# Will this change to a Trainium2 kernel pass its check?

The kernel runs 3 model parts in a row (vith, minicpm2, bitnet) on the 8 cores of one Trainium2 chip. It is written with Tile and Bass and kept as a source tree under src/, which a build step joins into one file. The check builds it, runs it in the instruction-level simulator with the race detector on, and compares the outputs with a reference. The source before the change passes.

## The change

~~~diff
--- a/src/schedule.py
+++ b/src/schedule.py
@@ -27,12 +27,12 @@
 def _vith(k, stream):
     k.stage = "v_qkv"
     weave(k, "v_qkv0", v_qkv.run(k, V0), (stream.beside(6), 0, 1))
-    weave(k, "v_qkv1", v_qkv.run(k, V1), (stream.beside(6), 0, 1))
+    weave(k, "v_qkv1", v_qkv.run(k, V1), (stream.beside(5), 0, 1))
     weave(k, "m_tables", m_tables.turn(k))
     weave(k, "b_tables", b_tables.build(k))
     k.stage = "v_attn"
     mixed = {}
-    weave(k, "v_attn", v_attention.run(k, mixed), (stream.beside(8, 2), 0, 1), (warm(k, banks.SUM, 10, 1), 0, 1), (by(3, v_oproj.run(k, V0, mixed=mixed)), 7, 1))
+    weave(k, "v_attn", v_attention.run(k, mixed), (stream.beside(10), 0, 1), (warm(k, banks.SUM, 10, 1), 0, 1), (by(3, v_oproj.run(k, V0, mixed=mixed)), 7, 1))
     v_oproj.share(k, V0)
     weave(k, "v_oproj1", v_oproj.run(k, V1, banks=banks.HIGH))
     v_oproj.share(k, V1)
@@ -42,11 +42,11 @@
     weave(k, "v_norm1", b_cache.turns(k, keys), (v_norms.second(k, V1), 2, 1), (m_mlp.clear(k), 7, 1))
     v_norms.share(k, V1)
     k.stage = "v_mlp"
-    weave(k, "v_up0", v_mlp.up(k, V0), (stream.beside(6), 0, 1))
-    weave(k, "v_down0", v_mlp.down(k, V0), (stream.beside(5), 0, 1))
+    weave(k, "v_up0", v_mlp.up(k, V0), (stream.beside(3), 0, 1))
+    weave(k, "v_down0", v_mlp.down(k, V0))
     v_oproj.share(k, V0)
     weave(k, "v_up1", v_mlp.up(k, V1, banks=banks.HIGH[:2]))
-    weave(k, "v_down1", v_mlp.down(k, V1, every=5), (_v0_to_m(k), 1, 1), (stream.beside(4), 0, 1))
+    weave(k, "v_down1", v_mlp.down(k, V1, every=5), (_v0_to_m(k), 1, 1), (stream.beside(3), 0, 1))
     m_norms.share(k, A)
     m_norms.share(k, B)
     v_oproj.share(k, V1)
@@ -70,12 +70,12 @@
     m_norms.share(k, A)
     weave(k, "v_rows1", v_output.turn(k, V1, banks.TURNS))
     v_output.store(k, V1)
-    weave(k, "m_gatea", m_mlp.gate_up(k, A, every=12, lag=1), (m_attention.run(k, B, (2,)), 0, 1), (stream.beside(5), 0, 1))
+    weave(k, "m_gatea", m_mlp.gate_up(k, A, every=12, lag=1), (m_attention.run(k, B, (2,)), 0, 1), (stream.beside(6, 2), 0, 1))
     weave(k, "m_downa", m_mlp.down(k, A))
     m_oproj.share(k, A)
     weave(k, "m_oprojb", m_oproj.run(k, B, banks=banks.HIGH))
     m_oproj.share(k, B)
-    weave(k, "m_qkvc", m_qkv.run(k, C))
+    weave(k, "m_qkvc", m_qkv.run(k, C), (stream.beside(5, 2), 0, 1))
     k.stage = "m_c"
     weave(k, "b_first", _a_to_bitnet(k), (warm(k, 0, 2, 2), 0, 1))
     b_norms.share(k)
@@ -85,10 +85,10 @@
     yield from b_norms.first(k, k.dve.count)
 def _bitnet(k, stream):
     k.stage = "b_attn"
-    weave(k, "b_qkv", b_qkv.run(k), (stream.beside(5, 3, "dve"), 0, 1), (b_norms.keep_input(k), 0, 1))
+    weave(k, "b_qkv", b_qkv.run(k), (b_norms.keep_input(k), 0, 1))
     b_qkv.share(k)
     b_norms.slices(k)
-    weave(k, "m_attnc1", m_attention.run(k, C, (1,)), (warm(k, 0, 4, 2), 0, 1))
+    weave(k, "m_attnc1", m_attention.run(k, C, (1,)), (stream.beside(6, 2), 0, 1), (warm(k, 0, 4, 2), 0, 1))
     m_output.store(k, A)
     weave(k, "b_rope", b_rope.run(k), (warm(k, 3, 2, 2), 0, 1))
     weave(k, "m_norm2b", m_norms.second(k, B), (warm(k, 0, 2, 2), 0, 1))
~~~

## Review

The change moves and resizes stream.beside side jobs in src/schedule.py: fewer pieces within v_mlp, new ones beside m_qkvc and m_attnc1, none beside b_qkv. Where is the stream defined, and which lines call beside?

~~~text
$ grep -rnE 'beside|stream' src
src/main.py:6:from src.common.stream import Stream
src/minicpm2/plan.py:3:from src.common.stream import Load
src/schedule.py:9:def _start(k, stream):
src/schedule.py:14:    stream.now(3)
src/schedule.py:27:def _vith(k, stream):
src/schedule.py:29:    weave(k, "v_qkv0", v_qkv.run(k, V0), (stream.beside(6), 0, 1))
src/schedule.py:30:    weave(k, "v_qkv1", v_qkv.run(k, V1), (stream.beside(6), 0, 1))
src/schedule.py:35:    weave(k, "v_attn", v_attention.run(k, mixed), (stream.beside(8, 2), 0, 1), (warm(k, banks.SUM, 10, 1), 0, 1), (by(3, v_oproj.run(k, V0, mixed=mixed)), 7, 1))
src/schedule.py:45:    weave(k, "v_up0", v_mlp.up(k, V0), (stream.beside(6), 0, 1))
src/schedule.py:46:    weave(k, "v_down0", v_mlp.down(k, V0), (stream.beside(5), 0, 1))
src/schedule.py:49:    weave(k, "v_down1", v_mlp.down(k, V1, every=5), (_v0_to_m(k), 1, 1), (stream.beside(4), 0, 1))
src/schedule.py:60:def _minicpm2(k, stream):
src/schedule.py:63:    weave(k, "m_attna", m_attention.run(k, A), (m_qkv.run(k, B), 0, 1), (stream.beside(8, 2), 0, 1), (v_output.turn(k, V0, (2, 2)), 0, 1))
src/schedule.py:73:    weave(k, "m_gatea", m_mlp.gate_up(k, A, every=12, lag=1), (m_attention.run(k, B, (2,)), 0, 1), (stream.beside(5), 0, 1))
src/schedule.py:86:def _bitnet(k, stream):
src/schedule.py:88:    weave(k, "b_qkv", b_qkv.run(k), (stream.beside(5, 3, "dve"), 0, 1), (b_norms.keep_input(k), 0, 1))
src/schedule.py:100:    weave(k, "m_attnc2", m_attention.run(k, C, (2,)), (m_mlp.gate_up(k, B, 0, 2, every=12), 0, 1), (stream.beside(10, 4), 3, 1))
src/schedule.py:114:    weave(k, "b_gate", b_mlp.gate(k), (stream.beside(8, 4, "dve"), 0, 1))
src/schedule.py:132:def run(k, stream):
src/schedule.py:134:    _start(k, stream)
src/schedule.py:135:    _vith(k, stream)
src/schedule.py:136:    _minicpm2(k, stream)
src/schedule.py:137:    _bitnet(k, stream)
src/common/stream.py:39:    def beside(self, count, each=1, behind="pe"):
src/vith/plan.py:3:from src.common.stream import Load
src/bitnet/plan.py:3:from src.common.stream import Load
~~~

The grep shows that Stream is in src/common/stream.py. How does Stream.beside place loads, and what do each and behind do?

~~~text
$ cat -n src/common/stream.py | sed -n '1,80p'
1	from src.common.section import section
2	RING = 6
3	class Load:
4	    def __init__(self, name, src, stage, view=lambda t: t[:], cut=1):
5	        self.name, self.src, self.stage, self.view, self.cut = name, src, stage, view, cut
6	    def pieces(self):
7	        return [(self, i) for i in range(self.cut)]
8	    def operands(self, k, i):
9	        dst, src = self.view(k.sb[self.name]), self.src(k)
10	        if self.cut == 1:
11	            return dst, src
12	        n = dst.shape[1]
13	        lo, hi = i * n // self.cut, (i + 1) * n // self.cut
14	        return dst[:, lo:hi], src[:, lo:hi]
15	class Stream:
16	    def __init__(self, k, loads, stages):
17	        self.k, self.stages = k, stages
18	        self.queue = [piece for load in loads for piece in load.pieces()]
19	        self.issued, self.counts = 0, {}
20	        self.ring = [k.tc.alloc_semaphore(f"load{i}") for i in range(RING)]
21	    def _issue(self):
22	        k, (load, i) = self.k, self.queue.pop(0)
23	        assert self.stages.index(load.stage) <= self.stages.index(k.stage), f"{load.name} is not due in {k.stage}"
24	        if self.counts.get("section") is not k.done:
25	            self.counts = {"section": k.done}
26	        slot = self.issued % RING
27	        sem, before = self.ring[slot], self.counts.get(slot, 0)
28	        if before:
29	            k.nc.sync.wait_ge(sem, before)
30	        dst, src = load.operands(k, i)
31	        k.nc.sync.dma_start(dst, src).then_inc(sem, 16)
32	        self.counts[slot] = before + 16
33	        k.done.setdefault((sem, before + 16), []).append(k.sb[load.name][:])
34	        self.issued += 1
35	    def now(self, count):
36	        for _ in range(count):
37	            with section(self.k, f"load_{self.issued}"):
38	                self._issue()
39	    def beside(self, count, each=1, behind="pe"):
40	        k = self.k
41	        line = getattr(k, behind)
42	        while not line.count:
43	            yield
44	        while count > 0:
45	            k.nc.sync.wait_ge(line.sem, line.count)
46	            for _ in range(min(each, count)):
47	                self._issue()
48	            count -= each
49	            yield
~~~

The diff shows the edited weave calls with just a few lines around them, and the grep shows _bitnet at src/schedule.py line 86. How do lines 80 to the end run _bitnet?

~~~text
$ cat -n src/schedule.py | sed -n '80,150p'
80	    weave(k, "b_first", _a_to_bitnet(k), (warm(k, 0, 2, 2), 0, 1))
81	    b_norms.share(k)
82	    weave(k, "m_attnc0", m_attention.run(k, C, (0,)), (m_output.turn(k, A, (1, 2)), 0, 1), (warm(k, 0, 4, 2), 0, 1))
83	def _a_to_bitnet(k):
84	    yield from m_output.finish(k, A)
85	    yield from b_norms.first(k, k.dve.count)
86	def _bitnet(k, stream):
87	    k.stage = "b_attn"
88	    weave(k, "b_qkv", b_qkv.run(k), (stream.beside(5, 3, "dve"), 0, 1), (b_norms.keep_input(k), 0, 1))
89	    b_qkv.share(k)
90	    b_norms.slices(k)
91	    weave(k, "m_attnc1", m_attention.run(k, C, (1,)), (warm(k, 0, 4, 2), 0, 1))
92	    m_output.store(k, A)
93	    weave(k, "b_rope", b_rope.run(k), (warm(k, 3, 2, 2), 0, 1))
94	    weave(k, "m_norm2b", m_norms.second(k, B), (warm(k, 0, 2, 2), 0, 1))
95	    m_norms.share(k, B)
96	    weave(k, "b_scores", b_scores.run(k, banks.B_KEYS, banks.B_ROWS, banks.B_BACK), (warm(k, 0, 2, 2), 0, 1))
97	    weave(k, "b_mix", b_mix.run(k))
98	    b_mix.share(k)
99	    k.stage = "b_oproj"
100	    weave(k, "m_attnc2", m_attention.run(k, C, (2,)), (m_mlp.gate_up(k, B, 0, 2, every=12), 0, 1), (stream.beside(10, 4), 3, 1))
101	    weave(k, "m_oprojc", m_oproj.run(k, C, banks=banks.WIDE))
102	    m_oproj.share(k, C)
103	    weave(k, "b_oproj", b_oproj.run(k))
104	    b_oproj.share(k)
105	    weave(k, "m_gateb1", m_mlp.gate_up(k, B, 2, 4, every=12))
106	    weave(k, "m_downb", m_mlp.down(k, B, banks=banks.WIDE))
107	    m_oproj.share(k, B)
108	    k.stage = "b_mlp"
109	    weave(k, "b_norm2", b_norms.second(k), (warm(k, 0, 2, 2), 0, 1))
110	    b_norms.share(k)
111	    weave(k, "m_norm2c", m_norms.second(k, C), (warm(k, 0, 2, 2), 0, 1))
112	    m_norms.share(k, C)
113	    weave(k, "warm_b_gate", warm(k, 3, 1, 8))
114	    weave(k, "b_gate", b_mlp.gate(k), (stream.beside(8, 4, "dve"), 0, 1))
115	    weave(k, "m_finb", m_output.finish(k, B))
116	    weave(k, "b_up", b_mlp.up(k), (m_output.turn(k, B, (2, 7)), 1, 1))
117	    b_mlp.share(k)
118	    m_output.store(k, B)
119	    v_output.to_dram(k)
120	    m_output.to_dram(k, A, B)
121	    k.stage = "tail"
122	    weave(k, "m_gatec", m_mlp.gate_up(k, C, every=12))
123	    for first in (True, False):
124	        weave(k, f"m_downc{first}", m_mlp.down(k, C, banks=(0, 1, 3), half=first))
125	        m_mlp.share_half(k, C, first)
126	    weave(k, "b_down", b_down.run(k))
127	    b_down.store(k)
128	    for first in (True, False):
129	        weave(k, f"m_finc{first}", m_output.finish(k, C, half=first))
130	        weave(k, f"m_rowsc{first}", m_output.turn(k, C, banks.TURNS, half=first))
131	        m_output.store_last(k, C, half=first)
132	def run(k, stream):
133	    k.stage = "start"
134	    _start(k, stream)
135	    _vith(k, stream)
136	    _minicpm2(k, stream)
137	    _bitnet(k, stream)
~~~

The grep shows src/main.py line 6 imports Stream. Which loads does src/main.py give it, and in which order?

~~~text
$ cat -n src/main.py | sed -n '1,80p'
1	from src.bitnet import plan as bitnet
2	from src.common import consts, exchange, norm, vectors
3	from src.common.arena import Arena
4	from src.common.hw import BF16
5	from src.common.kernel import Kernel
6	from src.common.stream import Stream
7	from src.minicpm2 import plan as minicpm2
8	from src.schedule import STAGES, run
9	from src.vith import plan as vith
10	RECEIVERS = ("v_hall", "v_rs", "m_hall", "m_rs", "b_hall", "b_mine", "b_xs", "b_hidall", "b_outall", "m_rowsall")
11	def input_shard_spec():
12	    return {**vith.SHARDS, **minicpm2.SHARDS, **bitnet.SHARDS}
13	def tile_stack_vith_minicpm2_bitnet_kernel(tc, ins, outs):
14	    nc = tc.nc
15	    arena = Arena(nc, consts.ENTRIES + vectors.ENTRIES + norm.ENTRIES + vith.ENTRIES + minicpm2.ENTRIES + bitnet.ENTRIES, STAGES)
16	    k = Kernel(tc, ins, outs, arena)
17	    k.dram = {"v_out": nc.dram_tensor("v_out", [512, 1280], BF16, addr_space="Shared"), "m_out": nc.dram_tensor("m_out", [512, 1536], BF16, addr_space="Shared")}
18	    receivers = [name for name in arena.sb if name.startswith(RECEIVERS)]
19	    with tc.manual_schedule(), exchange.opened(k, [*receivers, *k.dram.values()]):
20	        run(k, Stream(k, vith.LOADS + bitnet.KEYS + minicpm2.LOADS + bitnet.LOADS, STAGES))
~~~

The grep shows src/minicpm2/plan.py line 3 imports Load. Which minicpm2 weights are loaded?

~~~text
$ cat -n src/minicpm2/plan.py | sed -n '1,80p'
1	from src.common.hw import BF16, CORES, F32, MESH, TOKENS
2	from src.common.parts import THIRDS
3	from src.common.stream import Load
4	from src.minicpm2.config import DIM, HEADS, HIDDEN, HID_TILES, PART_TILES, TILES, WIDTH
5	SHARDS = {
6	    **{f"minicpm2_w_{n}": (None, MESH) for n in ("q", "k", "v", "gate", "up")},
7	    **{f"minicpm2_w_{n}": (MESH, None) for n in ("o", "down")},
8	}
9	PARTS = (HEADS + 2) * DIM
10	ENTRIES = [
11	    ("m_wqkv", (128, TILES, PARTS), BF16, "v_qkv", "m_c"),
12	    ("m_wo01", (128, WIDTH), BF16, "v_attn", "b_mlp"),
13	    ("m_wo2", (128, WIDTH), BF16, "v_attn", "b_mlp"),
14	    ("m_wgate", (128, TILES, HIDDEN), BF16, "v_attn", "tail"),
15	    ("m_wup", (128, TILES, HIDDEN), BF16, "v_attn", "tail"),
16	    ("m_wdown", (128, HID_TILES, WIDTH), BF16, "v_attn", "tail"),
17	    ("m_turn", (128, 128), BF16, "start", "m_c"),
18	    ("m_scale", (128, 2), F32, "start", "m_c"),
19	    ("m_trig", (128, 2, 4, 128), BF16, "start", "v_qkv"),
20	    ("m_cos", (128, TOKENS), BF16, "start", "m_c"),
21	    ("m_sin", (128, TOKENS), BF16, "start", "m_c"),
22	    ("m_raw", (128, 2, 256), BF16, "m_ab", "m_c"),
23	    ("m_t1", (128, 2, 256), F32, "m_ab", "m_c"),
24	    ("m_t2", (128, 2, 256), F32, "m_ab", "m_c"),
25	    ("m_vt", (DIM, TOKENS), BF16, "m_ab", "m_c"),
26	    ("m_q01", (128, TOKENS), BF16, "m_ab", "b_oproj"),
27	    ("m_kq", (128, TOKENS), BF16, "m_ab", "b_oproj"),
28	    ("m_k2", (128, TOKENS), BF16, "m_ab", "b_oproj"),
29	    ("m_v", (128, 5, DIM), BF16, "m_ab", "b_oproj"),
30	    ("m_p", (128, 3, TOKENS), BF16, "v_qkv", "b_oproj"),
31	    ("m_stat", (128, 6, 4), F32, "m_ab", "b_oproj"),
32	    ("m_rowsall", (32, CORES, WIDTH), BF16, "tail", "end"),
33	    ("m_rowsa", (12, WIDTH), BF16, "m_c", "end"),
34	    ("rows0", (32, WIDTH), BF16, "m_ab", "end"),
35	    ("rows1", (32, WIDTH), BF16, "m_ab", "end"),
36	    ("rows2", (32, WIDTH // 2), BF16, "tail", "end"),
37	    ("m_gate", (128, 512), F32, "m_ab", "tail"),
38	]
39	_LIVES = {
40	    "a": (("m_ab", "m_ab"), "m_ab", ("m_ab", "m_ab"), "m_c"),
41	    "b": (("m_ab", "m_ab"), "m_ab", ("b_attn", "b_oproj"), "b_mlp"),
42	    "c": (("m_c", "b_attn"), "b_oproj", ("b_mlp", "tail"), "tail"),
43	}
44	for _p in THIRDS:
45	    _n, _w = _p.name, _p.width
46	    _attn, _oproj, _mlp, _out = _LIVES[_n]
47	    ENTRIES += [
48	        (f"m_x{_n}", (128, TILES, _w), F32, "m_ab", _out),
49	        (f"m_h{_n}", (128, TILES, _w), BF16, "m_ab" if _n == "c" else "v_mlp", _mlp[0]),
50	        (f"m_hall{_n}", (128, CORES, TILES * _w), BF16, "v_mlp", _mlp[1]),
51	        (f"m_pt{_n}", (128, HEADS, max(PART_TILES[_n]) + 1, _p.count), BF16, *_attn),
52	        (f"m_mix01{_n}", (128, _p.count), BF16, _attn[0], _oproj),
53	        (f"m_mix2{_n}", (128, _p.count), BF16, _attn[0], _oproj),
54	        (f"m_part{_n}", (128, CORES, TILES * _w), BF16, _oproj, _out),
55	        (f"m_rs{_n}", (128, CORES, TILES * _w), BF16, {"a": "v_mlp", "b": "v_mlp", "c": "b_attn"}[_n], _out),
56	        (f"m_hid{_n}", (128, HID_TILES, _p.count), BF16, *_mlp),
57	        (f"m_y{_n}", (128, TILES, _w), BF16, "b_mlp" if _n == "b" else _out, "end"),
58	    ]
59	def _tiles(name, p=128, cols=slice(None)):
60	    return lambda k: k.ins[name][:, cols].rearrange("(t p) m -> p t m", p=p)
61	def _part(lo, hi):
62	    return lambda t: t[:, :, lo:hi]
63	LOADS = [
64	    Load("m_wqkv", _tiles("minicpm2_w_q", cols=slice(0, 128)), "v_qkv", _part(0, 128)),
65	    Load("m_wqkv", _tiles("minicpm2_w_k"), "v_qkv", _part(128, 192)),
66	    Load("m_wqkv", _tiles("minicpm2_w_q", cols=slice(128, 192)), "v_qkv", _part(192, 256)),
67	    Load("m_wqkv", _tiles("minicpm2_w_v"), "v_qkv", _part(256, 320)),
68	    Load("m_wo01", lambda k: k.ins["minicpm2_w_o"][0:128, :], "v_attn"),
69	    Load("m_wo2", lambda k: k.ins["minicpm2_w_o"][128:192, :], "v_attn", lambda t: t[0:64, :]),
70	    Load("m_wgate", _tiles("minicpm2_w_gate"), "v_attn", cut=4),
71	    Load("m_wup", _tiles("minicpm2_w_up"), "v_attn", cut=4),
72	    Load("m_wdown", lambda k: k.ins["minicpm2_w_down"][0:384, :].rearrange("(t p) m -> p t m", p=128), "v_attn", lambda t: t[:, 0:3, :], cut=3),
73	    Load("m_wdown", lambda k: k.ins["minicpm2_w_down"][384:480, :], "v_attn", lambda t: t[32:128, 3, :]),
74	]
~~~

The grep shows src/vith/plan.py line 3 imports Load. Which vith weights are loaded?

~~~text
$ cat -n src/vith/plan.py | sed -n '1,80p'
1	from src.common.hw import BF16, CORES, F32, MESH, OWN, TOKENS
2	from src.common.parts import HALVES, V0
3	from src.common.stream import Load
4	from src.vith.config import DIM, HEADS, HIDDEN, HID_TILES, MINE, TILES, WIDTH
5	SHARDS = {
6	    **{f"vith_w_{n}": (None, MESH) for n in ("q", "k", "v", "up")},
7	    **{f"vith_b_{n}": (MESH,) for n in ("q", "k", "v", "up")},
8	    "vith_w_o": (MESH, None),
9	    "vith_w_down": (MESH, None),
10	}
11	ENTRIES = [
12	    ("v_wq", (128, TILES, MINE), BF16, "start", "v_qkv"),
13	    ("v_wk", (128, TILES, MINE), BF16, "start", "v_qkv"),
14	    ("v_wv", (128, TILES, MINE), BF16, "start", "v_qkv"),
15	    ("v_wo", (DIM, HEADS, WIDTH), BF16, "start", "v_attn"),
16	    ("v_wup", (128, TILES, HIDDEN), BF16, "start", "v_mlp"),
17	    ("v_wdown", (128, HID_TILES, WIDTH), BF16, "start", "v_mlp"),
18	    ("v_ga", (128, TILES), BF16, "start", "start"),
19	    ("v_ba", (128, TILES), BF16, "start", "start"),
20	    ("v_xtok", (OWN, WIDTH), BF16, "start", "start"),
21	    ("v_xperm", (128, TILES, OWN), BF16, "start", "start"),
22	    ("v_q", (DIM, HEADS, TOKENS), BF16, "v_qkv", "v_attn"),
23	    ("v_k", (DIM, HEADS, TOKENS), BF16, "v_qkv", "v_attn"),
24	    ("v_vt", (DIM, HEADS, TOKENS), BF16, "v_qkv", "v_qkv"),
25	    ("v_v", (128, 4, MINE), BF16, "v_qkv", "v_attn"),
26	    ("v_p", (128, 3, TOKENS), BF16, "v_attn", "v_attn"),
27	    ("v_stat", (128, 8, 4), F32, "v_attn", "v_attn"),
28	]
29	for _p in HALVES:
30	    _n, _w = _p.name, _p.width
31	    ENTRIES += [
32	        (f"v_x{_n}", (128, TILES, _w), F32, "start", "m_ab"),
33	        (f"v_h{_n}", (128, TILES, _w), BF16, "start", "v_mlp"),
34	        (f"v_x16{_n}", (128, TILES, _w), BF16, "v_attn", "v_mlp"),
35	        (f"v_hall{_n}", (128, CORES, TILES * _w), BF16, "start", "v_mlp"),
36	        (f"v_pt{_n}", (128, HEADS, 4, _p.count), BF16, "v_attn", "v_attn"),
37	        (f"v_mix{_n}", (DIM, HEADS, _p.count), BF16, "v_attn", "v_attn"),
38	        (f"v_part{_n}", (128, CORES, TILES * _w), BF16, "v_attn", "v_mlp" if _p is V0 else "m_ab"),
39	        (f"v_rs{_n}", (128, CORES, TILES * _w), BF16, "start", "v_mlp" if _p is V0 else "m_ab"),
40	        (f"v_hid{_n}", (128, HID_TILES, _p.count), BF16, "v_mlp", "v_mlp"),
41	        (f"v_y{_n}", (128, TILES, _w), BF16, "v_mlp", "m_ab"),
42	    ]
43	def _rows(name, p=128):
44	    return lambda k: k.ins[name][:, :].rearrange("(t p) m -> p t m", p=p)
45	def _perm(name):
46	    return lambda k: k.ins[name][:, :].rearrange("(p t) m -> p t m", t=TILES)
47	LOADS = [
48	    Load("v_wv", _perm("vith_w_v"), "start"),
49	    Load("v_wq", _perm("vith_w_q"), "start"),
50	    Load("v_wk", _perm("vith_w_k"), "start"),
51	    Load("v_wo", _rows("vith_w_o", DIM), "start"),
52	    Load("v_wup", _rows("vith_w_up"), "start", cut=5),
53	    Load("v_wdown", _rows("vith_w_down"), "start", cut=5),
54	]
~~~

The grep shows src/bitnet/plan.py line 3 imports Load. Which bitnet weights are loaded?

~~~text
$ cat -n src/bitnet/plan.py | sed -n '1,80p'
1	from src.bitnet.config import COLS, DIM, HALF, HEADS, HID, HIDDEN, HID_TILES, KV, KV_COLS, MINE, OUT_COLS, PAIRS, PAST, Q_COLS, QKV, SEQS, TILES, WIDTH
2	from src.common.hw import BF16, CORES, F32, MESH
3	from src.common.stream import Load
4	SHARDS = {
5	    **{f"bitnet_w_{n}": (None, MESH) for n in ("q", "k", "v", "o", "gate", "up", "down")},
6	    "bitnet_k_past": (MESH, None, None, None),
7	    "bitnet_v_past": (MESH, None, None, None),
8	}
9	ENTRIES = [
10	    ("b_kraw", (128, PAIRS, DIM), BF16, "v_qkv", "v_mlp"),
11	    ("b_kt", (128, PAIRS, PAST), BF16, "v_attn", "b_attn"),
12	    ("b_v", (128, PAIRS, DIM), BF16, "m_ab", "b_attn"),
13	    ("b_wqkv", (128, TILES, QKV), BF16, "m_ab", "b_attn"),
14	    ("b_wo", (128, TILES, OUT_COLS), BF16, "b_attn", "b_oproj"),
15	    ("b_wgate", (128, TILES, HIDDEN), BF16, "b_oproj", "tail"),
16	    ("b_wup", (128, TILES, HIDDEN), BF16, "b_oproj", "tail"),
17	    ("b_wdown", (HID, CORES * HID_TILES, OUT_COLS), BF16, "b_mlp", "end"),
18	    ("b_trig", (128, 2), BF16, "start", "v_qkv"),
19	    ("b_sgn", (128, 2), F32, "start", "v_qkv"),
20	    ("b_rot", (128, 128), BF16, "start", "b_attn"),
21	    ("b_x", (128, TILES, MINE), F32, "m_c", "tail"),
22	    ("b_h", (128, TILES, MINE), BF16, "m_c", "tail"),
23	    ("b_hall", (128, CORES, TILES * MINE), BF16, "m_ab", "tail"),
24	    ("b_ht", (128, TILES, SEQS), BF16, "b_attn", "tail"),
25	    ("b_xtok", (MINE, WIDTH), BF16, "m_c", "b_attn"),
26	    ("b_xs", (SEQS, OUT_COLS), BF16, "m_ab", "tail"),
27	    ("b_x1s", (SEQS, OUT_COLS), F32, "b_oproj", "end"),
28	    ("b_qkv", (SEQS, QKV), BF16, "b_attn", "b_attn"),
29	    ("b_mine", (MINE, CORES * QKV), BF16, "m_c", "b_mlp"),
30	    ("b_t", (128, QKV * CORES // DIM, MINE), BF16, "b_attn", "b_attn"),
31	    ("b_q", (128, HEADS, MINE), BF16, "b_attn", "b_attn"),
32	    ("b_k", (128, KV, MINE), F32, "b_attn", "b_attn"),
33	    ("b_prod", (128, COLS), F32, "b_attn", "b_attn"),
34	    ("b_st", (128, COLS), F32, "b_attn", "b_attn"),
35	    ("b_p", (HALF, 2, PAST + 2), BF16, "b_attn", "b_attn"),
36	    ("b_stat", (HALF, 8), F32, "b_attn", "b_attn"),
37	    ("b_pt", (128, COLS), BF16, "b_attn", "b_attn"),
38	    ("b_pn", (1, COLS), BF16, "b_attn", "b_attn"),
39	    ("b_mnew", (128, COLS), F32, "b_attn", "b_attn"),
40	    ("b_mix", (128, HEADS, MINE), BF16, "b_attn", "b_oproj"),
41	    ("b_y", (SEQS, OUT_COLS), BF16, "b_oproj", "b_oproj"),
42	    ("b_relu", (SEQS, HIDDEN), F32, "b_mlp", "tail"),
43	    ("b_hid", (SEQS, HIDDEN), BF16, "b_mlp", "tail"),
44	    ("b_hidt", (HID, HID_TILES * SEQS), BF16, "b_mlp", "end"),
45	    ("b_hidall", (HID, CORES, HID_TILES * SEQS), BF16, "b_mlp", "end"),
46	    ("b_out", (SEQS, OUT_COLS), BF16, "b_mlp", "end"),
47	    ("b_outall", (SEQS, CORES, OUT_COLS), BF16, "b_mlp", "end"),
48	]
49	def _tiles(name, p=128):
50	    return lambda k: k.ins[name][:, :].rearrange("(t p) m -> p t m", p=p)
51	def _part(lo, hi):
52	    return lambda t: t[:, :, lo:hi]
53	def _pairs(name):
54	    return lambda k: k.ins[name][:, :, :, :].rearrange("b h s e -> s (b h) e")
55	KV_END = Q_COLS + KV_COLS
56	KEYS = [Load("b_kraw", _pairs("bitnet_k_past"), "v_qkv", cut=6)]
57	LOADS = [
58	    Load("b_wqkv", _tiles("bitnet_w_q"), "m_ab", _part(0, Q_COLS), cut=5),
59	    Load("b_wqkv", _tiles("bitnet_w_k"), "m_ab", _part(Q_COLS, KV_END)),
60	    Load("b_wqkv", _tiles("bitnet_w_v"), "m_ab", _part(KV_END, QKV)),
61	    Load("b_v", _pairs("bitnet_v_past"), "m_ab", cut=6),
62	    Load("b_wo", _tiles("bitnet_w_o"), "b_attn", cut=5),
63	    Load("b_wgate", _tiles("bitnet_w_gate"), "b_oproj", cut=5),
64	    Load("b_wup", _tiles("bitnet_w_up"), "b_oproj", cut=5),
65	    Load("b_wdown", _tiles("bitnet_w_down", HID), "b_mlp", cut=8),
66	]
~~~

LOADS and the Stream calls now give counts to check: 14 vith, 6 key, 18 minicpm2 and 36 bitnet pieces make 74, while the changed calls issue 3+6+5+10+3+3+8+6+5+6+10+8 = 73. The hazards are the 74th piece left unread or unwritten, late loads and ring counts. Which lines read or write b_wdown and the other bitnet weights in src?

~~~text
$ grep -rnE 'b_wdown|b_wup|b_wgate|b_wo"|b_wqkv|\bb_v"' src
src/bitnet/down.py:12:        mm = nc.tensor.matmul(ps, lhsT=hid[:, t, :], rhs=sb["b_wdown"][:, t, :], start=t == 0, stop=t == steps - 1)
src/bitnet/down.py:15:    k.finish(pe=[B_DOWN, "b_hidall", "b_wdown"], dve=[B_DOWN, "b_x1s", "b_out"])
src/bitnet/mix.py:18:        mm = pe.matmul(out[:, c : c + 4], lhsT=sb["b_v"][:, pair, :], rhs=sb["b_pt"][:, c : c + 4], start=True, stop=True)
src/bitnet/mix.py:21:    k.finish(pe=[*B_MIX, "b_v", "b_pt", "b_pn", "ones"], dve=[*B_MIX, "b_mnew", "b_t", "b_mix"])
src/bitnet/mlp.py:13:    v = yield from product.run(k, ps, sb["b_ht"], sb["b_wgate"], ready)
src/bitnet/mlp.py:18:    k.finish(pe=[B_GATE, "b_ht", "b_wgate"], dve=["b_ht", "b_hall"], act=[B_GATE, "b_ht", "b_hall", "b_relu"])
src/bitnet/mlp.py:23:    v = yield from product.run(k, ps, sb["b_ht"], sb["b_wup"])
src/bitnet/mlp.py:33:    k.finish(pe=[B_UP, B_HID, "b_ht", "b_wup", "b_hid", "ident"], dve=[B_UP, B_HID, "b_relu", "b_hid", "b_hidt"])
src/bitnet/plan.py:12:    ("b_v", (128, PAIRS, DIM), BF16, "m_ab", "b_attn"),
src/bitnet/plan.py:13:    ("b_wqkv", (128, TILES, QKV), BF16, "m_ab", "b_attn"),
src/bitnet/plan.py:14:    ("b_wo", (128, TILES, OUT_COLS), BF16, "b_attn", "b_oproj"),
src/bitnet/plan.py:15:    ("b_wgate", (128, TILES, HIDDEN), BF16, "b_oproj", "tail"),
src/bitnet/plan.py:16:    ("b_wup", (128, TILES, HIDDEN), BF16, "b_oproj", "tail"),
src/bitnet/plan.py:17:    ("b_wdown", (HID, CORES * HID_TILES, OUT_COLS), BF16, "b_mlp", "end"),
src/bitnet/plan.py:58:    Load("b_wqkv", _tiles("bitnet_w_q"), "m_ab", _part(0, Q_COLS), cut=5),
src/bitnet/plan.py:59:    Load("b_wqkv", _tiles("bitnet_w_k"), "m_ab", _part(Q_COLS, KV_END)),
src/bitnet/plan.py:60:    Load("b_wqkv", _tiles("bitnet_w_v"), "m_ab", _part(KV_END, QKV)),
src/bitnet/plan.py:61:    Load("b_v", _pairs("bitnet_v_past"), "m_ab", cut=6),
src/bitnet/plan.py:62:    Load("b_wo", _tiles("bitnet_w_o"), "b_attn", cut=5),
src/bitnet/plan.py:63:    Load("b_wgate", _tiles("bitnet_w_gate"), "b_oproj", cut=5),
src/bitnet/plan.py:64:    Load("b_wup", _tiles("bitnet_w_up"), "b_oproj", cut=5),
src/bitnet/plan.py:65:    Load("b_wdown", _tiles("bitnet_w_down", HID), "b_mlp", cut=8),
src/bitnet/qkv.py:11:    v = yield from product.run(k, ps, sb["b_ht"], sb["b_wqkv"], ready)
src/bitnet/qkv.py:16:    k.finish(pe=[B_QKV, "b_ht", "b_wqkv"], dve=[B_QKV, "b_ht", "b_hall", "b_qkv"], act=[B_QKV, "b_ht", "b_hall", "b_qkv"])
src/bitnet/oproj.py:12:    v = yield from product.run(k, ps, sb["b_ht"], sb["b_wo"], ready)
src/bitnet/oproj.py:17:    k.finish(pe=[B_OPROJ, "b_ht", "b_wo"], dve=[B_OPROJ, "b_ht", "b_hall", "b_xs", "b_x1s"], act=[B_OPROJ, "b_ht", "b_hall", "b_y"])
~~~

src/common/stream.py showed that beside yields after each group and issues min(each, count) pieces. Does weave in src/common/section.py drain a side job to its end?

~~~text
$ cat -n src/common/section.py | sed -n '1,80p'
1	from contextlib import contextmanager
2	SETS = 3
3	class Line:
4	    def __init__(self, tc, name):
5	        self.sem, self.count = tc.alloc_semaphore(name), 0
6	    def mark(self, inst):
7	        inst.then_inc(self.sem, 1)
8	        self.count += 1
9	        return self.count
10	def wait(engine, line, count):
11	    if count:
12	        engine.wait_ge(line.sem, count)
13	class Lines:
14	    def __init__(self, tc):
15	        self.sets = [{n: Line(tc, f"{n}{i}") for n in ("pe", "act", "dve", "pool")} for i in range(SETS)]
16	        self.turn = 0
17	    def next(self):
18	        self.turn += 1
19	        lines = self.sets[self.turn % SETS]
20	        for line in lines.values():
21	            line.count = 0
22	        return lines
23	@contextmanager
24	def section(k, name):
25	    lines = k.lines.next()
26	    k.pe, k.act, k.dve, k.pool = (lines[n] for n in ("pe", "act", "dve", "pool"))
27	    k.done = {}
28	    with k.tc.tile_critical(name=name, done=k.done):
29	        yield
30	        for line in lines.values():
31	            if line.count:
32	                k.done.setdefault((line.sem, line.count), [])
33	def weave(k, name, main, *others):
34	    with section(k, name):
35	        for i, _ in enumerate(main):
36	            for stage, first, every in others:
37	                if i >= first and (i - first) % every == 0:
38	                    next(stage, None)
39	        for stage, _, _ in others:
40	            for _ in stage:
41	                pass
~~~

src/common/section.py lines 35 to 41 drain side jobs, so 73 of 74 pieces are issued and the last b_wdown piece stays unissued. The grep showed the lines of src/bitnet/down.py that use b_wdown. Which columns t does b_down read, and is the whole tile read, including the last eighth?

~~~text
$ cat -n src/bitnet/down.py | sed -n '1,40p'
1	from src.bitnet.config import HID_TILES, OUT_COLS, SEQS
2	from src.common import exchange
3	from src.common.banks import B_DOWN
4	from src.common.hw import ALU, CORES
5	from src.common.section import wait
6	def run(k):
7	    nc, sb = k.nc, k.sb
8	    hid = sb["b_hidall"][:].rearrange("p r (m n) -> p (r m) n", n=SEQS)
9	    steps = CORES * HID_TILES
10	    ps = k.bank(B_DOWN, SEQS, OUT_COLS)
11	    for t in range(steps):
12	        mm = nc.tensor.matmul(ps, lhsT=hid[:, t, :], rhs=sb["b_wdown"][:, t, :], start=t == 0, stop=t == steps - 1)
13	    wait(nc.vector, k.pe, k.pe.mark(mm))
14	    k.dve.mark(nc.vector.tensor_tensor(sb["b_out"][:], ps, sb["b_x1s"][:], op=ALU.add))
15	    k.finish(pe=[B_DOWN, "b_hidall", "b_wdown"], dve=[B_DOWN, "b_x1s", "b_out"])
16	    yield
17	def store(k):
18	    sb = k.sb
19	    exchange.gather(k, sb["b_outall"][:], sb["b_out"][:])
20	    k.nc.sync.dma_start(k.outs[2][:, :].rearrange("n (r f) -> n r f", r=CORES), sb["b_outall"][:])
~~~

src/bitnet/down.py lines 9 to 12 read every t of b_wdown, and the unissued piece leaves its last columns with older bytes or none. How it is reported is still open. Where does the library check reads of SBUF against what was written?

~~~text
$ grep -rnE 'uninitialized|Uninitialized|last_writer|owner of|another tensor|other tensor' lib/concourse
(library or docs, not printed)
~~~

The search pointed to lib/concourse/bass_interp_rust.pyi lines 453 to 465. Is the read check on by default, and does it raise both for unwritten bytes and for bytes of another tensor?

~~~text
$ cat -n lib/concourse/bass_interp_rust.pyi | sed -n '445,475p'
(library or docs, not printed)
~~~

The read of bass_interp_rust.pyi showed that the check is on by default and raises for unwritten bytes and for another tensor's. One hazard stays: piece 74.

## Verdict

1. The change alters how many pieces some of the Stream.beside calls issue, drops two calls and adds two. The LOADS lists and bitnet.KEYS hold 14 + 6 + 18 + 36 = 74 pieces. Before: 3+6+6+8+6+5+4+8+5+5+10+8 = 74. Now: 3+6+5+10+3+3+8+6+5+6+10+8 = 73.
2. weave (section.py 35-41) drains a side job, but beside (stream.py 44-48) stops at its count, and src/main.py line 20 has no check for an empty queue. The last piece, i = 7 of b_wdown (plan.py line 65, cut=8), is never issued: the last eighth of the columns t.
3. b_down (down.py 11-12) multiplies every t of b_wdown. No other line of the grep writes b_wdown. Its bytes are unwritten or an earlier tile's, and the simulator's default check raises for both (bass_interp_rust.pyi 461-463).
4. Late loads: b_wqkv is pieces 39-45, before b_qkv; b_v 46-51 before b_mix; b_wo 52-56 before b_oproj; b_wup 62-66 before b_up. The hazard of late loads is closed for these.
5. Ring: stream.py 28-33 waits before reusing a slot within a section; line waits name counts already marked. The risk that weighs most is step 3, and it should fire.

Forecast: bad read.

## The check

~~~text
tile_stack_vith_minicpm2_bitnet.py: 50 modules, 1744 lines
E   concourse.bass_interp.WorkerFailure: Worker process crashed during simulation: 2 (exit code 1), 4 (exit code 1), 5 (exit code 1)
E   Worker 2 raised RuntimeError: Attempt to read data for sbuf tensor timed_kernel/b_wdown_222 (id: 135) accessed memory that's potentially conflicting with
E     - timed_kernel/b_wqkv_218 (debug: Some(OpDebugInfo(OpDebugInfoData { op_name: None, tensorizer_id: None, filename: Some("tile_stack_vith_minicpm2_bitnet.py"), lineno: Some(56), bass_funcname: Some("common_arena__Arena.__init__"), kernel_name: Some("test_tile_stack_vith_minicpm2_bitnet:timed_kernel"), 
E    [len(self.mem_ids) = 165]
E   caused by RuntimeError: in instruction I-3859: OpDebugInfo(OpDebugInfoData { op_name: None, tensorizer_id: None, filename: Some("tile_stack_vith_minicpm2_bitnet.py"), lineno: Some(332), bass_funcname: Some("bitnet_down__run"), kernel_name: Some("test_tile_stack_vith_minicpm2_bitnet:timed_kernel"), 
E   (The other workers' errors are in this exception's `raised`, and on stderr.)
1 failed
~~~

## Finding the cause

The run answered: a bad read of b_wdown in b_down, with bytes last written as b_wqkv, as step 3 of the verdict had it. How does src/schedule.py now write each stream call, and do the counts still sum to 73?

~~~text
$ grep -rnE 'stream\.' src/schedule.py
14:    stream.now(3)
29:    weave(k, "v_qkv0", v_qkv.run(k, V0), (stream.beside(6), 0, 1))
30:    weave(k, "v_qkv1", v_qkv.run(k, V1), (stream.beside(5), 0, 1))
35:    weave(k, "v_attn", v_attention.run(k, mixed), (stream.beside(10), 0, 1), (warm(k, banks.SUM, 10, 1), 0, 1), (by(3, v_oproj.run(k, V0, mixed=mixed)), 7, 1))
45:    weave(k, "v_up0", v_mlp.up(k, V0), (stream.beside(3), 0, 1))
49:    weave(k, "v_down1", v_mlp.down(k, V1, every=5), (_v0_to_m(k), 1, 1), (stream.beside(3), 0, 1))
63:    weave(k, "m_attna", m_attention.run(k, A), (m_qkv.run(k, B), 0, 1), (stream.beside(8, 2), 0, 1), (v_output.turn(k, V0, (2, 2)), 0, 1))
73:    weave(k, "m_gatea", m_mlp.gate_up(k, A, every=12, lag=1), (m_attention.run(k, B, (2,)), 0, 1), (stream.beside(6, 2), 0, 1))
78:    weave(k, "m_qkvc", m_qkv.run(k, C), (stream.beside(5, 2), 0, 1))
91:    weave(k, "m_attnc1", m_attention.run(k, C, (1,)), (stream.beside(6, 2), 0, 1), (warm(k, 0, 4, 2), 0, 1))
100:    weave(k, "m_attnc2", m_attention.run(k, C, (2,)), (m_mlp.gate_up(k, B, 0, 2, every=12), 0, 1), (stream.beside(10, 4), 3, 1))
114:    weave(k, "b_gate", b_mlp.gate(k), (stream.beside(8, 4, "dve"), 0, 1))
~~~

The grep answered: the twelve counts at lines 14 to 114 of src/schedule.py still sum to 73 against 74 pieces. A seventh piece in m_attnc1 is b_wo's last (56), due in b_attn; then m_attnc2 issues 57 to 66 and b_gate 67 to 74. Does the kernel pass with that count?

The message names b_down reading b_wdown over bytes last written as b_wqkv, an earlier tile on the same arena bytes. Line 12 of src/bitnet/down.py reads all 32 columns t of b_wdown, which is loaded by eight stream pieces (src/bitnet/plan.py line 65). The changed src/schedule.py issues 3+6+5+10+3+3+8+6+5+6+10+8 = 73 pieces, while the plans queue 14+6+18+36 = 74. The last b_gate call (line 114) therefore takes piece 66 of b_wup and just seven of b_wdown, 67 to 73; columns 28 to 31 are never loaded. The change removed 1+3+5+1+5 = 15 pieces and added 2+1+5+6 = 14; the new call beside m_attnc1 (line 91) is the natural place for the lost one.

~~~diff
--- a/src/schedule.py
+++ b/src/schedule.py
@@ -88,7 +88,7 @@
     weave(k, "b_qkv", b_qkv.run(k), (b_norms.keep_input(k), 0, 1))
     b_qkv.share(k)
     b_norms.slices(k)
-    weave(k, "m_attnc1", m_attention.run(k, C, (1,)), (stream.beside(6, 2), 0, 1), (warm(k, 0, 4, 2), 0, 1))
+    weave(k, "m_attnc1", m_attention.run(k, C, (1,)), (stream.beside(7, 2), 0, 1), (warm(k, 0, 4, 2), 0, 1))
     m_output.store(k, A)
     weave(k, "b_rope", b_rope.run(k), (warm(k, 3, 2, 2), 0, 1))
     weave(k, "m_norm2b", m_norms.second(k, B), (warm(k, 0, 2, 2), 0, 1))
~~~

The kernel should pass: all 74 pieces are issued, the seventh in m_attnc1 is the last of b_wo and due in b_attn, b_gate again loads eight b_wdown pieces, and the outputs should match the reference.

~~~text
tile_stack_vith_minicpm2_bitnet.py: 50 modules, 1744 lines
Relative error of output 0 in the simulator: 3.357e-03
Relative error of output 1 in the simulator: 3.805e-03
Relative error of output 2 in the simulator: 6.495e-03
1 passed
~~~

## Why

The stream in src/common/stream.py issues the queued loads in order, and each beside call stops at its own count. The plans queue 14 + 6 + 18 + 36 = 74 pieces. The changed counts in src/schedule.py sum to 73, so the last of the eight pieces of b_wdown was not issued, while b_down in src/bitnet/down.py reads every column t. The run stopped in b_down, on a read of b_wdown reported as potentially conflicting with b_wqkv. Raising the count beside m_attnc1 from 6 to 7, the only edit of the fix, made the kernel pass, which bears out the missing piece as the cause.

In these runs the kernel passed where the stream counts summed to the 74 queued pieces, before the change and after the fix, and failed where they summed to 73.

Read before the verdict: src/common/stream.py:1-80, src/schedule.py:80-150, src/main.py:1-80, src/minicpm2/plan.py:1-80, src/vith/plan.py:1-80, src/bitnet/plan.py:1-80, src/common/section.py:1-80, src/bitnet/down.py:1-40, lib/concourse/bass_interp_rust.pyi:445-475.
